# Will this change to a Trainium2 kernel pass its check?

The kernel runs 3 model parts in a row (wan, longf, mobilellm) on the 8 cores of one Trainium2 chip. It is written with Tile and Bass and kept as a source tree under src/, which a build step joins into one file. The check builds it, runs it in the instruction-level simulator with the race detector on, and compares the outputs with a reference. The source before the change passes.

## The change

~~~diff
--- a/src/wan/layer.py
+++ b/src/wan/layer.py
@@ -4,8 +4,9 @@
 from src.wan.proj import TURN
 def begin(ctx, clear_first, fetch_more):
     a = ctx.arena
+    start.inputs(ctx)
+    mod.activate(ctx)
     clear_first(ctx)
-    start.inputs(ctx)
     ctx.stream.ahead(3)
     start.vectors(ctx)
     ctx.stream.ahead(4)
@@ -15,14 +16,12 @@
     start.more_vectors(ctx)
     fetch_more()
     ctx.consts.cast()
-    mod.activate(ctx)
     mod.condition(ctx)
-    part, res = mod.own_part(ctx, ["w_mod_a"]), [a.next("x0h") for _ in range(2)]
+    res = [a.next("x0h") for _ in range(2)]
+    drain(mod.own_part(ctx, ["w_mod_a"]))
     for t in range(2):
         ln1.stats(ctx, t)
-    ln1.normalize(ctx, 0)
-    drain(part)
-    ln1.normalize(ctx, 1)
+        ln1.normalize(ctx, t)
     start.products(ctx)
     drain(mod.land(ctx, 0, ctx.nc.tensor))
     ln1.modulate(ctx)
--- a/src/wan/start.py
+++ b/src/wan/start.py
@@ -14,7 +14,7 @@
     a = ctx.arena
     fetch(ctx, ctx.nc.scalar, "cs", [(a["cs_rows"][:, i], ctx.ins[n].rearrange("(t p) e -> p t e", p=128)) for i, n in enumerate(("wan_cos", "wan_sin"))], [a["cs_rows"]])
 def source_vectors(ctx):
-    ctx.vecs["source"] = Vectors(ctx, "s_", [(n, ctx.ins["wan_" + n]) for n in ("b_ck", "g_ckn", "g_cqn")], ctx.nc.scalar)
+    ctx.vecs["source"] = Vectors(ctx, "s_", [(n, ctx.ins["wan_" + n]) for n in ("b_ck", "g_ckn", "g_cqn")], ctx.nc.sync)
 def more_vectors(ctx):
     names = ["b_cq", "b_v", "b_cv", "b_o", "b_co", "b_down", "b_up"]
     ctx.vecs["wan"] = Vectors(ctx, "w_", [(n, ctx.ins["wan_" + n]) for n in names], ctx.nc.sync)
~~~

## Review

The diff reorders start.inputs, mod.activate and clear_first in begin, and pulls ln1.normalize(ctx, 0) behind the whole drain of mod.own_part. This read of src/wan/layer.py, the first file of the diff, asks which calls stand between the moved ones.

~~~text
$ cat -n src/wan/layer.py | sed -n '1,60p'
1	from src.common.order import drain, play
2	from src.wan import attention, cross, ffn, ln1, mod, proj, reduce, source, start
3	from src.wan.config import HEADS, T
4	from src.wan.proj import TURN
5	def begin(ctx, clear_first, fetch_more):
6	    a = ctx.arena
7	    clear_first(ctx)
8	    start.inputs(ctx)
9	    ctx.stream.ahead(3)
10	    start.vectors(ctx)
11	    ctx.stream.ahead(4)
12	    start.memory_rows(ctx)
13	    start.source_vectors(ctx)
14	    ctx.stream.ahead(1)
15	    start.more_vectors(ctx)
16	    fetch_more()
17	    ctx.consts.cast()
18	    mod.activate(ctx)
19	    mod.condition(ctx)
20	    part, res = mod.own_part(ctx, ["w_mod_a"]), [a.next("x0h") for _ in range(2)]
21	    for t in range(2):
22	        ln1.stats(ctx, t)
23	    ln1.normalize(ctx, 0)
24	    drain(part)
25	    ln1.normalize(ctx, 1)
26	    start.products(ctx)
27	    drain(mod.land(ctx, 0, ctx.nc.tensor))
28	    ln1.modulate(ctx)
29	    return res
30	def after_keys(ctx, res):
31	    start.rotary(ctx)
32	    yield
33	    for t in range(2):
34	        ln1.residual(ctx, t, res[t])
35	        yield
36	    start.source_products(ctx)
37	    yield
38	def keys(ctx):
39	    a, nc, vec = ctx.arena, ctx.nc, ctx.vecs["early"]
40	    sq, sums = a.next("sq"), []
41	    def done(j, xg):
42	        t3 = a.next("t3")
43	        proj.rope(ctx, xg, lambda t1, t2: nc.vector.tensor_add(t3[:], t1[:], t2[:]))
44	        sums.append(t3)
45	    yield from proj.heads(ctx, "w_k", lambda k: a["hT"][:, :, k, :], lambda i: vec.col("g_kn", i), lambda i: a["bg"][:, 6 + i:7 + i],
46	                          lambda i: vec.col("b_k", i), sq, done)
47	    t = proj.post_key_sums(ctx, "kstat", sq, "kstat", "kstat_in")
48	    yield
49	    rk = a.next("rk")
50	    proj.key_scale(ctx, "kstat", t, "kstat", "kstat_in", rk)
51	    wide = rk[:].unsqueeze(1).broadcast_to([128, 2, T])
52	    for j in range(3):
53	        nc.vector.tensor_mul(a["k_own"][:, 2 * j:2 * j + 2, :], sums[j][:], wide)
54	    ctx.k_sent = ctx.net.gather("k", *ctx.k_in, a["k_own"])
55	    yield
56	def values(ctx):
57	    a = ctx.arena
58	    yield from proj.values(ctx, "w_v", lambda t, k: a["hT"][:, t, k, :], a["v_own"])
59	    ctx.v_sent = ctx.net.gather("v", *ctx.v_in, a["v_own"])
60	    yield
~~~

The calls between are stream.ahead, start.vectors, memory_rows, source_vectors, more_vectors, fetch_more and consts.cast; clear_first is a parameter, and its content is not shown here. This read of src/wan/mod.py, imported in line 2 of layer.py, asks which tiles and engines activate, condition and own_part use, and whether activate depends on consts.cast or clear_first.

~~~text
$ cat -n src/wan/mod.py | sed -n '1,60p'
1	from src.common.matmul import accumulate
2	from src.common.tables import SILU
3	from src.common.types import ACT, ALU, BF16, F32
4	from src.common.exchange import RANKS, Send
5	from src.wan.config import KT
6	RING = (4, 5, 6, 7)
7	def condition(ctx):
8	    nc, a = ctx.nc, ctx.arena
9	    ps = ctx.banks.take(RING, (128, 12), BF16)
10	    nc.tensor.transpose(ps[:], a["cond_rows"][:], ctx.consts.ident[:12, :12])
11	    nc.vector.tensor_copy(a["condT"][:], ps[:])
12	    ctx.vecs["b_mod"].turn(RING)
13	def activate(ctx):
14	    rows = ctx.arena["cond_rows"]
15	    ctx.tables.use(SILU)
16	    ctx.nc.scalar.activation(rows[:], rows[:], ACT.Silu)
17	def own_part(ctx, slots):
18	    nc, a, n = ctx.nc, ctx.arena, 3 * len(slots)
19	    cond, ps, own, rows = a["condT"], ctx.banks.take((0,), (128, n), F32), a.next("mod_own"), a.next("mod_rows")
20	    for c, slot in enumerate(slots):
21	        w = ctx.stream.get(slot, shape=(12, 384))
22	        for j in range(3):
23	            accumulate(nc, ps[:, 3 * c + j:3 * c + j + 1],
24	                       [(w[:, k, 128 * j:128 * j + 128], cond[:, k:k + 1]) for k in range(KT)])
25	    yield
26	    nc.vector.tensor_copy(own[:, 0:n], ps[:])
27	    yield
28	    ps = ctx.banks.take((0,), (n, 128), F32)
29	    nc.tensor.transpose(ps[:], own[:, 0:n], ctx.consts.exact[:])
30	    yield
31	    nc.vector.tensor_copy(rows[0:n], ps[:])
32	    dst = a.next("mods_rows")
33	    ctx.mod_sent = n, dst, ctx.net.post(f"mod{n}", lambda r: [Send(q, dst[n * r:n * r + n, :], rows[0:n], 8) for q in range(RANKS)], [dst], [rows])
34	    yield
35	def land(ctx, at, engine):
36	    nc, a, (n, rows, t) = ctx.nc, ctx.arena, ctx.mod_sent
37	    ctx.net.land(t, engine)
38	    ps = ctx.banks.take((0,), (128, RANKS * n), F32)
39	    nc.tensor.transpose(ps[:], rows[0:RANKS * n], ctx.consts.exact[:RANKS * n, :RANKS * n])
40	    yield
41	    nc.vector.tensor_add(a["mods"][:, at:at + RANKS * n], ps[:], ctx.vecs["b_mod"].col("b_mod", at, RANKS * n))
42	    i = 0 if at == 0 else 1
43	    nc.vector.tensor_scalar(a["mod_plus"][:, i, :], mod(ctx, 3 * i + 1, 0, KT), 1.0, None, op0=ALU.add)
44	    ctx.net.retire(f"mod{n}", nc.vector)
45	    yield
46	def biases(ctx):
47	    nc, a, vec = ctx.nc, ctx.arena, ctx.vecs["wan"]
48	    for i, (k, b) in enumerate(((2, "b_o"), (5, "b_down"))):
49	        nc.vector.scalar_tensor_tensor(a["mod_bias"][:, i, :], mod(ctx, k, 0, KT), 0.5, vec.col(b, 0, KT), op0=ALU.mult, op1=ALU.mult)
50	    nc.vector.tensor_scalar(a["mod_bias"][:, 2, :], vec.col("b_co", 0, KT), 0.5, None, op0=ALU.mult)
51	def mod(ctx, i, k=0, n=1):
52	    a = 12 * i + k
53	    return ctx.arena["mods"][:, a:a + n]
~~~

activate (lines 13-16) names neither consts nor clear_first; it switches the table through ctx.tables.use(SILU) and rewrites cond_rows in place on nc.scalar, while own_part posts mod_rows in line 33. This read of src/wan/start.py, in the diff, asks who loads cond_rows and which queues inputs and source_vectors use.

~~~text
$ cat -n src/wan/start.py | sed -n '1,50p'
1	from src.common.fetch import fetch
2	from src.common.transpose import rows_to_cols
3	from src.common.vectors import Vectors
4	from src.wan.config import KT
5	RING = (4, 5, 6, 7)
6	def inputs(ctx):
7	    nc, a, ins = ctx.nc, ctx.arena, ctx.ins
8	    fetch(ctx, nc.sync, "cond", [(a["cond_rows"][:], ins["wan_cond"].rearrange("o (t p) -> (o t) p", p=128))], [a["cond_rows"]])
9	    x = a["x_rows"]
10	    fetch(ctx, nc.scalar, "x", [(x[:, t, :], ins["wan_x"][128 * t:128 * t + 128, :]) for t in range(2)], [x])
11	    ctx.vecs["b_mod"] = Vectors(ctx, "b_", [("b_mod", ins["wan_b_mod"])], nc.scalar)
12	def vectors(ctx):
13	    ctx.vecs["early"] = Vectors(ctx, "e_", [(n, ctx.ins["wan_" + n]) for n in ("b_q", "b_k", "g_qn", "g_kn")], ctx.nc.scalar)
14	    a = ctx.arena
15	    fetch(ctx, ctx.nc.scalar, "cs", [(a["cs_rows"][:, i], ctx.ins[n].rearrange("(t p) e -> p t e", p=128)) for i, n in enumerate(("wan_cos", "wan_sin"))], [a["cs_rows"]])
16	def source_vectors(ctx):
17	    ctx.vecs["source"] = Vectors(ctx, "s_", [(n, ctx.ins["wan_" + n]) for n in ("b_ck", "g_ckn", "g_cqn")], ctx.nc.scalar)
18	def more_vectors(ctx):
19	    names = ["b_cq", "b_v", "b_cv", "b_o", "b_co", "b_down", "b_up"]
20	    ctx.vecs["wan"] = Vectors(ctx, "w_", [(n, ctx.ins["wan_" + n]) for n in names], ctx.nc.sync)
21	def products(ctx):
22	    v = ctx.vecs["early"]
23	    v.turn(RING)
24	    ctx.nc.vector.tensor_mul(ctx.arena["bg"][:, 0:12], v.col("b_q", 0, 12), v.col("g_qn", 0, 12))
25	def source_products(ctx):
26	    nc, a, v = ctx.nc, ctx.arena, ctx.vecs["source"]
27	    v.turn(RING)
28	    nc.vector.tensor_mul(a["gg"][:], v.col("g_ckn", 0, 2), v.col("g_cqn", 0, 2))
29	    nc.vector.tensor_mul(a["bg_source"][:], v.col("b_ck", 0, 2), a["gg"][:])
30	def rotary(ctx):
31	    nc, a = ctx.nc, ctx.arena
32	    rows, twice = a["cs_rows"], a["cs_twice"]
33	    for i in range(2):
34	        dup = twice[:, i].rearrange("p t (e two) -> p t e two", two=2)
35	        nc.gpsimd.tensor_copy(dup, rows[:, i].unsqueeze(3).broadcast_to([128, 2, 64, 2]))
36	    for i in range(2):
37	        out = a[("cosT", "sinT")[i]]
38	        for t in range(2):
39	            rows_to_cols(ctx, RING, twice[:, i, t, :], 1, lambda k0, n, ps: nc.vector.tensor_copy(out[:, 128 * t:128 * t + 128], ps[:, 0, :]))
40	def memory_rows(ctx):
41	    rows = ctx.arena["mem_rows"]
42	    fetch(ctx, ctx.nc.sync, "mem", [(rows[:], ctx.ins["wan_mem"].rearrange("(t p) d -> p t d", p=128))], [rows])
43	def memory(ctx):
44	    nc, a = ctx.nc, ctx.arena
45	    for t in range(2):
46	        cols = a["memT"][:, :, 128 * t:128 * t + 128]
47	        rows_to_cols(ctx, RING, a["mem_rows"][:, t], KT, lambda k0, n, ps: nc.scalar.copy(cols[:, k0:k0 + n, :], ps[:, :, :]), 6)
48	        yield
~~~

activate (lines 13-16 of src/wan/mod.py) calls ctx.tables.use(SILU), and begin takes clear_first as a parameter; neither body is printed yet. This grep asks where clear_first, fetch_more, layer.begin and the table state are defined and used across src/.

~~~text
$ grep -rnE 'clear_first|fetch_more|begin\(|tables\.use|Tables\(|SILU|class Vectors|"source"|def fetch\(' src
src/wan/cross.py:53:        ctx.tables.use(LN_EXP)
src/wan/layer.py:5:def begin(ctx, clear_first, fetch_more):
src/wan/layer.py:7:    clear_first(ctx)
src/wan/layer.py:16:    fetch_more()
src/wan/layer.py:78:    ctx.net.retire("source", ctx.nc.vector)
src/wan/layer.py:82:def run(ctx, clear_first, fetch_more, prepare, half_done):
src/wan/layer.py:85:    res = begin(ctx, clear_first, fetch_more)
src/wan/start.py:17:    ctx.vecs["source"] = Vectors(ctx, "s_", [(n, ctx.ins["wan_" + n]) for n in ("b_ck", "g_ckn", "g_cqn")], ctx.nc.scalar)
src/wan/start.py:26:    nc, a, v = ctx.nc, ctx.arena, ctx.vecs["source"]
src/wan/source.py:9:    nc, a, vec = ctx.nc, ctx.arena, ctx.vecs["source"]
src/wan/source.py:40:    return ctx.net.post("source", table, [ck, cv, sums], [a["ck_part"], a["cv_part"], a["ck_sum"]])
src/wan/mod.py:2:from src.common.tables import SILU
src/wan/mod.py:15:    ctx.tables.use(SILU)
src/wan/ffn.py:49:        ctx.tables.use(GELU)
src/mobilellm/layer.py:13:def clear_first(ctx):
src/mobilellm/sublayer.py:4:from src.common.tables import SILU
src/mobilellm/sublayer.py:54:        ctx.tables.use(SILU)
src/schedule.py:28:    ctx.net, ctx.rank, ctx.tables = Net(tc), nc.partition_id(), Tables(nc)
src/schedule.py:34:        rest = wan.run(ctx, lambda c: (longf_qkv.halo_buffers(c), mobilellm.clear_first(c)), lambda: (longf_start.fetches(ctx), mobilellm_start.fetches(ctx)),
src/common/tables.py:2:GELU, SILU = "gelu_apprx_tanh_and_others", "silu_and_others"
src/common/vectors.py:3:class Vectors:
src/common/fetch.py:1:def fetch(ctx, engine, name, pairs, tiles):
src/common/softmax.py:12:    ctx.tables.use(LN_EXP)
src/common/norms.py:6:    ctx.tables.use(LN_EXP)
src/longf/sublayer.py:41:        ctx.tables.use(GELU)
~~~

start.inputs loads cond_rows on nc.sync before activate; x and b_mod go through nc.scalar (lines 8-11). The grep put clear_first and halo_buffers in src/schedule.py line 34 and table users in norms.py and elsewhere. This read of src/common/tables.py, from the SILU import, asks whether a table load is tied to the activations around it.

~~~text
$ cat -n src/common/tables.py | sed -n '1,40p'
1	LN_EXP = "natural_log_exp_and_others"
2	GELU, SILU = "gelu_apprx_tanh_and_others", "silu_and_others"
3	class Tables:
4	    def __init__(self, nc):
5	        self.nc, self.current = nc, None
6	    def use(self, name):
7	        if self.current != name:
8	            self.nc.scalar.preload_act_table_set(name)
9	            self.current = name
~~~

The load runs on nc.scalar in lines 7-9, and those lines show no tie to an activation beyond emission on that engine. This read of src/wan/ln1.py, from the stats and normalize calls in the diff, asks which tiles both t passes share, whether normalize(0) before stats(1) overwrites anything, and which tables they use.

~~~text
$ cat -n src/wan/ln1.py | sed -n '1,45p'
1	from src.common.norms import row_stats
2	from src.common.transpose import rows_to_cols
3	from src.common.types import ACT, ALU
4	from src.wan.config import EPS, KT
5	from src.wan.mod import mod
6	RING = (4, 5, 6, 7)
7	def stats(ctx, t):
8	    row_stats(ctx, ctx.arena["mv"][:, t, :], ctx.arena["bn"][:, t], ctx.arena["x_rows"][:, t, :], EPS)
9	def normalize(ctx, t):
10	    nc, a = ctx.nc, ctx.arena
11	    x, n, mv, nT = a["x_rows"], a["n_rows"], a["mv"], a["nT"]
12	    nc.vector.tensor_scalar(n[:, t, :], x[:, t, :], mv[:, t, 0:1], mv[:, t, 1:2], op0=ALU.subtract, op1=ALU.mult)
13	    rows_to_cols(ctx, RING, n[:, t], KT, lambda k0, m, ps: nc.vector.tensor_copy(nT[:, t, k0:k0 + m, :], ps[:, :, :]), 6)
14	def residual(ctx, t, half_res):
15	    nc = ctx.nc
16	    rows_to_cols(ctx, RING, ctx.arena["x_rows"][:, t], KT, lambda k0, m, ps: nc.scalar.mul(half_res[:, k0:k0 + m, :], ps[:, :, :], 0.5), 6)
17	def modulate(ctx):
18	    nc, a = ctx.nc, ctx.arena
19	    nT, h, plus = a["nT"], a["hT"], a["mod_plus"]
20	    for k in range(KT):
21	        if k % 3 == 2:
22	            nc.scalar.activation(h[:, :, k, :], nT[:, :, k, :], ACT.Identity, bias=mod(ctx, 0, k), scale=plus[:, 0, k:k + 1])
23	        else:
24	            nc.vector.tensor_scalar(h[:, :, k, :], nT[:, :, k, :], plus[:, 0, k:k + 1], mod(ctx, 0, k), op0=ALU.mult, op1=ALU.add)
~~~

stats and normalize index x_rows, mv, bn, n_rows and nT by t, so the interleaving shares no index between the two passes; row_stats switches to LN_EXP in norms.py line 6. This read of src/common/vectors.py, for the source vectors whose engine argument the diff changes, asks how that engine is used and with what buffers.

~~~text
$ cat -n src/common/vectors.py | sed -n '1,40p'
1	from src.common.fetch import fetch
2	from src.common.types import BF16
3	class Vectors:
4	    def __init__(self, ctx, prefix, vectors, engine):
5	        self.ctx, self.rows, self.cols, self.at, self.n = ctx, ctx.arena[prefix + "vrows"], ctx.arena[prefix + "vcols"], {}, 0
6	        pairs = []
7	        for name, v in vectors:
8	            size = v.shape[0]
9	            full, rest = divmod(size, 128)
10	            a = self.at[name] = self.n
11	            if full:
12	                pairs.append((self.rows[a:a + full, :], v[0:full * 128].rearrange("(t p) -> t p", p=128)))
13	            if rest:
14	                pairs.append((self.rows[a + full:a + full + 1, 0:rest], v[full * 128:size].rearrange("(t p) -> t p", t=1)))
15	            self.n += full + bool(rest)
16	        assert self.n <= 128, (prefix, self.n)
17	        ctx.nc.vector.memset(self.rows[:], 0.0)
18	        fetch(ctx, engine, prefix + "vec", pairs, [self.rows])
19	    def turn(self, ring):
20	        nc, n = self.ctx.nc, self.n
21	        ps = self.ctx.banks.take(ring, (128, 128), BF16)
22	        nc.tensor.transpose(ps[:, :n], self.rows[:n, :], self.ctx.consts.ident[:n, :n])
23	        nc.vector.tensor_copy(self.cols[:, :n], ps[:, :n])
24	    def col(self, name, i=0, n=1):
25	        a = self.at[name] + i
26	        return self.cols[:, a:a + n]
27	def wide(cols, n):
28	    return cols.unsqueeze(2).broadcast_to([cols.shape[0], cols.shape[1], n])
~~~

The vector memset in line 17 precedes fetch in line 18, which gets the engine and the rows as tiles; whether fetch waits on that memset is not shown. This read of src/common/fetch.py, from that import, asks how a fetch picks its queue and semaphore, and how its readers and earlier tile users are ordered.

~~~text
$ cat -n src/common/fetch.py | sed -n '1,40p'
1	def fetch(ctx, engine, name, pairs, tiles):
2	    sem = ctx.tc.alloc_semaphore("fetch_" + name)
3	    with ctx.tc.tile_critical(done={(sem, 16 * len(pairs)): tiles}):
4	        for dst, src in pairs:
5	            engine.dma_start(out=dst, in_=src).then_inc(sem, 16)
~~~

fetch lines 2-5 allocate one semaphore per fetch and name done tiles; the earlier-write wait rests on tile_critical, which these lines do not show. This grep, from the arena names and clear_first and halo_buffers in the printed lines, asks where cond_rows, x_rows, mod tiles and halo_buffers are defined.

~~~text
$ grep -rnE 'def halo_buffers|class Arena|"cond_rows"|"x_rows"|"n_rows"|"mod_own"|"mod_rows"|"mods_rows"|"s_vrows|"e_vrows|"s_"|"x0h"|"mv"|"bn"|def row_stats|def next|halo_buffers|def __getitem__' src
src/wan/layer.py:20:    part, res = mod.own_part(ctx, ["w_mod_a"]), [a.next("x0h") for _ in range(2)]
src/wan/start.py:8:    fetch(ctx, nc.sync, "cond", [(a["cond_rows"][:], ins["wan_cond"].rearrange("o (t p) -> (o t) p", p=128))], [a["cond_rows"]])
src/wan/start.py:9:    x = a["x_rows"]
src/wan/start.py:17:    ctx.vecs["source"] = Vectors(ctx, "s_", [(n, ctx.ins["wan_" + n]) for n in ("b_ck", "g_ckn", "g_cqn")], ctx.nc.scalar)
src/wan/plan.py:10:        Buf("cond_rows", (12, 128), BF16, s, s), Buf("condT", (128, 12), BF16, s, "w_att"),
src/wan/plan.py:12:        Buf("e_vrows", (24, 128), BF16, s, "w_mod"), Buf("e_vcols", (128, 24), F32, s, "w_q"),
src/wan/plan.py:14:        Buf("s_vrows", (8, 128), BF16, s, "w_mem"), Buf("s_vcols", (128, 8), F32, s, "w_mem"),
src/wan/plan.py:16:        Buf("mod_own", (128, 6), F32, s, "w_att", copies=2), Buf("mod_rows", (6, 128), F32, s, "w_att", copies=2),
src/wan/plan.py:17:        Buf("mods_rows", (48, 128), F32, s, "w_att", copies=2), Buf("mods", (128, 72), F32, s, "w_down"),
src/wan/plan.py:19:        Buf("x_rows", (128, 2, 1536), BF16, s, "w_q"), Buf("n_rows", (128, 2, 1536), BF16, s, "w_mod"),
src/wan/plan.py:20:        Buf("bn", (128, 2, 3, 6), F32, s, s), Buf("mv", (128, 2, 2), F32, s, s),
src/wan/plan.py:25:        Buf("x0h", (128, KT, 128), BF16, s, "w_cross", copies=2), Buf("x2h", (128, 2, KT, 128), BF16, "w_up", "w_down"),
src/wan/mod.py:10:    nc.tensor.transpose(ps[:], a["cond_rows"][:], ctx.consts.ident[:12, :12])
src/wan/mod.py:14:    rows = ctx.arena["cond_rows"]
src/wan/mod.py:19:    cond, ps, own, rows = a["condT"], ctx.banks.take((0,), (128, n), F32), a.next("mod_own"), a.next("mod_rows")
src/wan/mod.py:32:    dst = a.next("mods_rows")
src/wan/ln1.py:8:    row_stats(ctx, ctx.arena["mv"][:, t, :], ctx.arena["bn"][:, t], ctx.arena["x_rows"][:, t, :], EPS)
src/wan/ln1.py:11:    x, n, mv, nT = a["x_rows"], a["n_rows"], a["mv"], a["nT"]
src/wan/ln1.py:16:    rows_to_cols(ctx, RING, ctx.arena["x_rows"][:, t], KT, lambda k0, m, ps: nc.scalar.mul(half_res[:, k0:k0 + m, :], ps[:, :, :], 0.5), 6)
src/schedule.py:34:        rest = wan.run(ctx, lambda c: (longf_qkv.halo_buffers(c), mobilellm.clear_first(c)), lambda: (longf_start.fetches(ctx), mobilellm_start.fetches(ctx)),
src/common/arena.py:48:class Arena:
src/common/arena.py:53:    def __getitem__(self, name):
src/common/arena.py:57:    def next(self, name):
src/common/norms.py:13:def row_stats(ctx, out, scratch, rows, eps):
src/longf/qkv.py:6:def halo_buffers(ctx):
~~~

plan.py lines 10-25 give cond_rows, condT, x_rows, n_rows, mv, bn, mod tiles and s_vrows lives starting at s, with separate ends; Arena's placing was not shown. This read of src/longf/qkv.py, from the grep's halo_buffers at line 6, asks which tiles and engine the moved clear uses and what posts into them.

~~~text
$ cat -n src/longf/qkv.py | sed -n '1,40p'
1	from src.common.exchange import Send
2	from src.common.matmul import accumulate
3	from src.common.types import ACT, ALU, F32
4	from src.longf.config import KT, OWN, SCALE, T, TILE
5	RING = (0, 1, 2, 3)
6	def halo_buffers(ctx):
7	    a, nc = ctx.arena, ctx.nc
8	    ctx.l_k_in, ctx.l_v_in = ([a.next(n) for _ in range(2)] for n in ("l_k_in", "l_v_in"))
9	    for t in (*ctx.l_k_in, *ctx.l_v_in):
10	        nc.gpsimd.memset(t[:], 0.0)
11	def _halo(ctx, name, own, dst):
12	    def table(r):
13	        g, s = divmod(r, 2)
14	        return ([Send(2 * g + 2 + s, dst[0][:], own[:], 8)] if g < 3 else []) + ([Send(2 * g - 2 + s, dst[1][:], own[:], 8)] if g else [])
15	    return ctx.net.post(name, table, list(dst), [own])
16	def project(ctx):
17	    nc, a, vec = ctx.nc, ctx.arena, ctx.vecs["longf"]
18	    x, q, k, v = a["l_x"], a["l_q"], a["l_k"], a["l_v"]
19	    wq, wk = (ctx.stream.get("l_qk", off, shape=(6, 384)) for off in (0, 2304))
20	    wv = ctx.stream.get("l_vo", shape=(6, 384))
21	    def columns(w):
22	        ps = ctx.banks.take(RING, (128, 3, T), F32)
23	        for i in range(3):
24	            accumulate(nc, ps[:, i, :], [(w[:, c, 128 * i:128 * i + 128], x[:, c, :]) for c in range(KT)])
25	        return ps
26	    ps = columns(wk)
27	    yield
28	    rows = [ctx.banks.take(RING, (TILE, OWN), F32) for _ in range(2)]
29	    for t in range(2):
30	        accumulate(nc, rows[t][:], [(x[:, c, TILE * t:TILE * t + TILE], wv[:, c, :]) for c in range(KT)])
31	    for i in range(3):
32	        nc.scalar.activation(k[:, i, :], ps[:, i, :], ACT.Identity, bias=vec.col("b_k", i))
33	    ctx.halo_k = _halo(ctx, "l_k", k, ctx.l_k_in)
34	    yield
35	    ps = columns(wq)
36	    for t in range(2):
37	        nc.scalar.copy(v[:, t, :], rows[t][:])
38	    ctx.halo_v = _halo(ctx, "l_v", v, ctx.l_v_in)
39	    yield
40	    for b in range(2):
~~~

halo_buffers clears l_k_in and l_v_in with nc.gpsimd.memset (lines 8-10), and _halo posts into them later; engines of the printed inputs and activate lines are sync, scalar and vector. This read of src/mobilellm/layer.py, the other half of clear_first by schedule.py line 34, asks which engine and tiles that half uses.

~~~text
$ cat -n src/mobilellm/layer.py | sed -n '1,40p'
1	from src.common.exchange import Send
2	from src.common.order import drain, play
3	from src.common.rank0 import store
4	from src.mobilellm import attention, qkv, start, sublayer
5	from src.mobilellm.sublayer import WIDTH
6	def prepare(ctx):
7	    ctx.vecs["mobilellm"].turn((4, 5, 6, 7))
8	    start.mask(ctx)
9	    yield
10	    ctx.nc.gpsimd.memset(ctx.arena["m_q"][:], 0.0)
11	    ctx.nc.gpsimd.memset(ctx.arena["m_kv"][:], 0.0)
12	    yield
13	def clear_first(ctx):
14	    ctx.m_kv_in = [ctx.arena.next("m_kv_in") for _ in range(3)]
15	    for t in ctx.m_kv_in:
16	        ctx.nc.gpsimd.memset(t[:], 0.0)
17	def send_third(ctx, c):
18	    y, hold = ctx.arena["m_y"], ctx.arena.next("m_hold")
19	    ctx.m_holds.append(hold)
20	    def table(r):
21	        g, s = divmod(r, 2)
22	        half, at = slice(192 * s, 192 * s + 192), WIDTH * c + 192 * s
23	        return [Send(0, hold[:, g, half], y[:, at:at + 192], 8)]
24	    ctx.m_rows_sent.append(ctx.net.post(f"y2{c}", table, [hold], [y]))
25	def store_rows(ctx):
26	    out = ctx.outs[2].rearrange("(g p) d -> p g d", p=128)
27	    for c, (t, hold) in enumerate(zip(ctx.m_rows_sent, ctx.m_holds)):
28	        ctx.net.land(t, ctx.nc.sync)
29	        store(ctx, out[:, :, WIDTH * c:WIDTH * c + WIDTH], hold[:])
30	def run(ctx, h, rows_sent, stores):
31	    a, net, nc = ctx.arena, ctx.net, ctx.nc
32	    ctx.m_rows_sent, ctx.m_holds = [], []
33	    drain(qkv.project(ctx, h))
34	    net.land(ctx.m_sent, nc.tensor)
35	    for name in ("m_in", "m_rows"):
36	        net.retire(name, nc.tensor)
37	    drain(attention.attend(ctx, [a["m_kv"], *ctx.m_kv_in]))
38	    net.retire("m_kv", nc.tensor)
39	    net.land(rows_sent, nc.vector)
40	    out = sublayer.attention_out(ctx, a["m_mix"])
~~~

mobilellm.clear_first clears m_kv_in with nc.gpsimd.memset too (lines 13-16), so both halves use gpsimd. This read of src/common/exchange.py, named by the imports of mod.py and layer.py, asks which engine own_part's earlier net.post runs on and what it waits for.

~~~text
$ cat -n src/common/exchange.py | sed -n '1,75p'
1	from dataclasses import dataclass, field
2	from concourse.replica_groups import get_cc_xor_peer_info
3	N_ARMS = 128
4	RANKS = 8
5	GROUPS = (2, 4, 6)
6	@dataclass
7	class Send:
8	    to: int
9	    out: object
10	    src: object
11	    engines: int = 16
12	    def count(self, rank):
13	        return min(self.engines, 16 if (self.to ^ rank) < 4 else 8)
14	@dataclass
15	class Line:
16	    recv: object
17	    sent: object
18	    arrived: int = 0
19	    left: int = 0
20	@dataclass
21	class Transfer:
22	    line: Line
23	    arrive: int
24	    leave: int
25	    dsts: list
26	    srcs: list
27	def _mask(full, n):
28	    bits = [b for b in range(16) if full >> b & 1][:n]
29	    return sum(1 << b for b in bits)
30	class Net:
31	    def __init__(self, tc):
32	        self.tc, self.nc, self.open, self.shared = tc, tc.nc, {}, {}
33	        self.lines, self.turn, self.pairs = 0, 0, [[], []]
34	    def _peer(self, arm, rank, to, n):
35	        p = get_cc_xor_peer_info(arm.logical, rank ^ to, node_id_4=arm.node_id_4)
36	        return dict(pid=p.peer_pid, routing_id=p.peer_routing_id, dma_engine_mask=_mask(p.peer_dma_mask, n))
37	    def local(self, name):
38	        if name not in self.shared:
39	            self.shared[name] = self.tc.alloc_semaphore("net_" + name)
40	        return self.shared[name]
41	    def line(self, name):
42	        self.lines += 1
43	        return Line(*(self.tc.alloc_semaphore(f"{name}{self.lines}_{end}", fresh=True) for end in ("recv", "sent")))
44	    def post(self, name, table, dsts, srcs, after=None, line=None):
45	        nc = self.nc
46	        sends = {r: table(r) for r in range(RANKS)}
47	        arrive = {r: sum(s.count(q) for q in sends for s in sends[q] if s.to == r) for r in range(RANKS)}
48	        leave = {r: sum(s.count(r) for s in sends[r]) for r in range(RANKS)}
49	        line = line or self.line(name)
50	        all_in, all_out = max(arrive.values()), max(leave.values())
51	        line.arrived, line.left = line.arrived + all_in, line.left + all_out
52	        t = Transfer(line, line.arrived, line.left, dsts, srcs)
53	        posted = self.local("posted")
54	        with self.tc.tile_critical(done={(posted, 1): srcs + dsts}):
55	            if after is not None:
56	                nc.gpsimd.wait_ge(after.line.recv, after.arrive)
57	            for arm in nc.gpsimd.switch_core_id(n=N_ARMS):
58	                r = arm.logical % RANKS
59	                for s in sends[r]:
60	                    nc.gpsimd.remote_dma(s.out, s.src, remote_sem=line.recv, local_sem=line.sent, **self._peer(arm, r, s.to, s.count(r)))
61	                for sem, short in ((line.recv, all_in - arrive[r]), (line.sent, all_out - leave[r])):
62	                    if short:
63	                        nc.gpsimd.sem_inc(sem, short)
64	            nc.gpsimd.nop().then_inc(posted, 1)
65	        self.open[name] = t
66	        return t
67	    def land(self, t, engine):
68	        here = self.local(f"here_{engine.engine.name}")
69	        with self.tc.tile_critical(done={(here, 1): t.dsts}):
70	            engine.wait_ge(t.line.recv, t.arrive)
71	            engine.clobber_nop([engine.lower_ap(d if _is_ap(d) else d[:]) for d in t.dsts])
72	            engine.nop().then_inc(here, 1)
73	        t.dsts = []
74	    def retire(self, name, engine):
75	        t = self.open.pop(name)
~~~

exchange.py line 54 onward shows post running remote_dma on gpsimd after any optional wait; the clears are emitted before post, also on gpsimd. The lowering of that order, Arena's body and consts.cast remain unread. Does the changed kernel pass the check?

## Verdict

1. The change moves inputs and activate before clear_first, drains own_part before the statistics, interleaves stats and normalize, and puts the source fetch on sync.
2. Silu: cond_rows is fetched in start.py line 8 with its own semaphore and done tile (fetch.py lines 2-5). inputs still precedes activate, and condition still follows. tables.use emits SILU on scalar just before Silu (mod.py lines 15-16); row_stats switches later. consts.cast was not read, so an effect on the table there is open, likely harmless.
3. Clears: halo_buffers and mobilellm.clear_first use gpsimd (qkv.py 8-10, layer.py 13-16). Post also sends on gpsimd (exchange.py 57-64), and the clears stay ahead of the first post in own_part. That the lowering keeps this order was not read.
4. Statistics: ln1.py lines 7-13 index every shared tile by t, so normalize(0) before stats(1) overwrites nothing. own_part uses bank 0, while these transposes use ring 4 to 7. x0h is still taken before the body of own_part runs.
5. Source queue: the semaphore and count stay per fetch. memory_rows and more_vectors already use sync on either side. The memset-before-fetch wait rests on tile_critical, unread, hence open but likely covered.
6. Memory: plan.py gives cond_rows, x_rows, n_rows, mv, bn, the mod tiles and s_vrows lives starting at s; Arena's placement was not read. The heaviest risk is peers writing halos before the clears.

Forecast: passes.

## The check

~~~text
tile_stack_wan_longf_mobilellm.py: 52 modules, 1929 lines
Relative error of output 0 in the simulator: 4.532e-03
Relative error of output 1 in the simulator: 7.582e-03
Relative error of output 2 in the simulator: 7.756e-03
1 passed
~~~

## What the pass rests on

The check passed with relative errors of at most 7.756e-03 in the three outputs; it does not show why. The change calls mod.activate right after start.inputs, which fetches cond_rows. This grep asks where lib/concourse/tile.py defines tile_critical.

~~~text
$ grep -rnE 'def tile_critical|done=|done:|def block_collective|class .*Critical' lib/concourse/tile.py
(nothing)
~~~

The pattern gave no line for lib/concourse/tile.py, so the place of tile_critical was not shown. This grep over lib/concourse, from the same call in fetch.py line 3, asks which file there names tile_critical.

~~~text
$ grep -rnE tile_critical lib/concourse
(library or docs, not printed)
~~~

The grep pointed to lib/concourse/tile_rust.pyi, lines 302, 673 and 849, for tile_critical. This read of that file from line 849 asks what the done mapping must hold, and whether a section accepts a written tile that done leaves out.

~~~text
$ cat -n lib/concourse/tile_rust.pyi | sed -n '849,928p'
(library or docs, not printed)
~~~

The stub lists done as an optional map from semaphore and count to tiles, but does not say whether a written tile may be left out. In the changed begin, start.inputs stands directly ahead of mod.activate, which rewrites cond_rows in place. What does the check report when those two calls are exchanged?

Safety rests on that emission order: fetch writes cond_rows first and names it as done, so the in-place Silu of src/wan/mod.py line 16 has a writer to follow. With the two calls exchanged, Silu is emitted before any write of cond_rows that the printed grep shows, so its read should find unwritten bytes; the later fetch then overwrites the result with raw cond rows.

~~~diff
--- a/src/wan/layer.py
+++ b/src/wan/layer.py
@@ -4,8 +4,8 @@
 from src.wan.proj import TURN
 def begin(ctx, clear_first, fetch_more):
     a = ctx.arena
+    mod.activate(ctx)
     start.inputs(ctx)
-    mod.activate(ctx)
     clear_first(ctx)
     ctx.stream.ahead(3)
     start.vectors(ctx)
~~~

The check should fail with a bad read: the activation of src/wan/mod.py line 16 would read cond_rows while it is uninitialized, likely reported by the simulator rather than by the build, on whichever workers raise first.

~~~text
tile_stack_wan_longf_mobilellm.py: 52 modules, 1929 lines
E   concourse.bass_interp.WorkerFailure: Worker process crashed during simulation: 2 (exit code 1), 3 (exit code 1), 4 (exit code 1), 5 (exit code 1), 6 (exit code 1), 7 (exit code 1)
E   Worker 2 raised RuntimeError: Attempt to read data for sbuf tensor cond_rows_0_128 (id: 19) accessed memory that's uninitialized [len(self.mem_ids) = 412]
E   caused by RuntimeError: in instruction I-130: OpDebugInfo(OpDebugInfoData { op_name: None, tensorizer_id: None, filename: Some("tile_stack_wan_longf_mobilellm.py"), lineno: Some(1331), bass_funcname: Some("wan_mod__activate"), kernel_name: Some("test_tile_stack_wan_longf_mobilellm:timed_kernel"), 
E   (The other workers' errors are in this exception's `raised`, and on stderr.)
1 failed
~~~

## Why

In the changed src/wan/layer.py, start.inputs still precedes mod.activate. So the fetch of cond_rows (src/wan/start.py line 8, on nc.sync, semaphore fetch_cond) is emitted before the Silu of src/wan/mod.py line 16, which rewrites that tile in place. The changed kernel passed with this order. With only those two calls exchanged, the check failed in wan_mod__activate: cond_rows was uninitialized, as forecast. That run isolates the order of these two calls. The runs do not isolate the later clears, the Silu ahead of consts.cast, the drain of own_part before the statistics, the interleaving of stats and normalize, or the source fetch on nc.sync; the pass covers them together. In these runs, the kernel held where the fetch of cond_rows was emitted before the Silu, and failed where the Silu came first.

Read before the verdict: src/wan/layer.py:1-60, src/wan/mod.py:1-60, src/wan/start.py:1-50, src/common/tables.py:1-40, src/wan/ln1.py:1-45, src/common/vectors.py:1-40, src/common/fetch.py:1-40, src/longf/qkv.py:1-40, src/mobilellm/layer.py:1-40, src/common/exchange.py:1-75.
